# Will this change to a Trainium2 kernel pass its check?

The kernel runs 3 model parts in a row (siglip, confl, internlm) on the 8 cores of one Trainium2 chip. It is written with Tile and Bass and kept as a source tree under src/, which a build step joins into one file. The check builds it, runs it in the instruction-level simulator with the race detector on, and compares the outputs with a reference. The source before the change passes.

## The change

~~~diff
--- a/src/common/plan.py
+++ b/src/common/plan.py
@@ -31,10 +31,12 @@
     yield chain(67776, 86272, ("hI", [128, 8, 128], BF), ("it1", [128, 384], F), ("it2", [128, 384], F), ("rot", [128, 384], F), ("vN", [128, 128], BF),
                 ("snew", [128, 2], F), ("qb", [128, 256], BF), ("qI", [128, 128, 2], BF), ("sT", [128, 256], F), ("im", [128, 4], F), ("isum", [128, 8], F),
                 ("iP", [128, 2, 128], F), ("iPb", [128, 2, 128], BF), ("idiag", [128, 2, 128], BF), ("iPT", [128, 128, 2], BF), ("mixI", [128, 256], BF))
-    yield chain(86272, 119936, ("sw_qkv", [128, 3, 9, 144], BF), ("sw_o", [72, 2, 1152], BF), ("sw_up", [128, 9, 538], BF), ("sw_down", [128, 5, 1152], BF))
-    yield chain(86272, 119936, ("vC", [128, 128, 128], BF))
-    yield chain(119936, 167040, ("cw_f1up", [128, 8, 512], BF), ("cw_f1down", [128, 4, 1024], BF), ("cw_qkv", [128, 3, 8, 128], BF), ("cw_o", [128, 1, 1024], BF),
+    yield chain(94880, 128480, ("sw_qkv", [128, 3, 9, 144], BF), ("sw_o", [72, 2, 1152], BF), ("sw_up", [128, 9, 538], BF), ("sw_down", [128, 5, 1152], BF))
+    yield chain(86272, 102656, ("vC0", [128, 64, 128], BF))
+    yield chain(102656, 110848, ("iw_o", [128, 2, 2048], BF))
+    yield chain(112096, 128480, ("vC1", [128, 64, 128], BF))
+    yield chain(128480, 175584, ("cw_f1up", [128, 8, 512], BF), ("cw_f1down", [128, 4, 1024], BF), ("cw_qkv", [128, 3, 8, 128], BF), ("cw_o", [128, 1, 1024], BF),
                 ("cw_pw1", [128, 2, 8, 128], BF), ("cw_pw2", [128, 1, 1024], BF), ("cw_f2up", [128, 8, 512], BF), ("cw_f2down", [128, 4, 1024], BF))
-    yield chain(119936, 144512, ("iw_qkv", [128, 16, 512], BF), ("iw_o", [128, 2, 2048], BF))
-    yield chain(167040, SLAB, ("kTc", [128, 128, 128], BF), ("kst", [128, 2, 16, 128], BF), ("ics", [128, 2, 64], BF))
+    yield chain(128480, 144864, ("iw_qkv", [128, 16, 512], BF))
+    yield chain(175584, SLAB, ("kTc", [128, 128, 128], BF), ("ics", [128, 2, 64], BF))
 
--- a/src/common/sems.py
+++ b/src/common/sems.py
@@ -1,9 +1,9 @@
 LOCAL = """up_pe up_act dn_pe dn_act dn_dve
 at_s at_m at_e at_p at_t at_c at_v at_x
-con_pool con_dve con_rows fin fin2 res_in vec_in2 n1_dve n1_pe n1_evd n1_act qk_pe qk_dve qk_act v_pe v_act v_dve res_pe res_act
+con_pool con_dve con_rows fin fin1 fin2 res_in vec_in2 n1_dve n1_pe n1_evd n1_act qk_pe qk_dve qk_act v_pe v_act v_dve res_pe res_act
 vec_in cst_dve cst_pool vec_pe vec_dve rot_pe rot_dve rot_act tab_pe tab_dve
 glu_pe glu_act glu_dve cv_pe cv_dve cv_tr cv_act
-sent kt_pe kt_act il_pe il_dve il_act fold_dve il_fold fold_pe fold_pool hand_pe y_dve""".split()
+sent kt_pe kt_act il_pe il_dve il_act fold_dve il_fold fold_pe fold_w hand_pe y_dve""".split()
 HALVES = ["own_pe", "own_dve"]
 REMOTE = ["gat0", "gat1", "sct0", "sct1", "conv", "yout", "last", "free"]
 class Sems:
--- /dev/null
+++ b/src/common/warm.py
@@ -0,0 +1,4 @@
+def warm(nc, a, n, bank):
+    for _ in range(n):
+        nc.tensor.matmul(a.f32(bank), a["ident"][:, :], a["noise"][:, :], start=True, stop=True, skip_group_check=True)
+
--- a/src/internlm/keys.py
+++ b/src/internlm/keys.py
@@ -1,14 +1,14 @@
 from src.internlm import plan
 GROUP = 8
 def chunk(nc, a, s, stream, c, banks):
-    t, st = nc.tensor, a["kst"][:, c % 2, :, :]
+    t = nc.tensor
     t.wait_ge(*stream.at(plan.KEYS + c))
     for i in range(2):
         ps, n = a.b16(banks[i]), 2 * c + i
         if n > 1:
             t.wait_ge(s.kt_act, n - 1)
         for b in range(GROUP):
-            x = t.transpose(ps[:, b * 128 : b * 128 + 128], st[:, GROUP * i + b, :], a["ident"][:, :])
+            x = t.transpose(ps[:, b * 128 : b * 128 + 128], a["kTc"][:, GROUP * n + b, :], a["ident"][:, :])
         x.then_inc(s.kt_pe, 1)
         nc.scalar.wait_ge(s.kt_pe, n + 1)
         nc.scalar.copy(a["kTc"][:, GROUP * n : GROUP * n + GROUP, :].rearrange("p b s -> p (b s)"), ps).then_inc(s.kt_act, 1)
--- a/src/internlm/mix.py
+++ b/src/internlm/mix.py
@@ -8,9 +8,10 @@
     t.matmul(ps, a["vN"][:, :], a["idiag"][:, :, :].rearrange("p g b -> p (g b)"), start=True, stop=False, skip_group_check=True)
     t.wait_ge(s.il_dve, 7)
     for b in range(B):
-        if b % plan.VB == 0:
-            t.wait_ge(*stream.at(plan.VALS + b // plan.VB))
-        x = t.matmul(out[:, b, :], a["vC"][:, b, :], a["iPT"][:, b, :], start=False, stop=b == B - 1, skip_group_check=True)
+        part, c = b // 64, b % 64
+        if c % plan.VB == 0:
+            t.wait_ge(*stream.at((plan.VALS2 if part else plan.VALS) + c // plan.VB))
+        x = t.matmul(out[:, b, :], a[f"vC{part}"][:, c, :], a["iPT"][:, b, :], start=False, stop=b == B - 1, skip_group_check=True)
     x.then_inc(s.il_pe, 1)
     nc.vector.wait_ge(s.il_pe, 7)
     nc.vector.tensor_copy(a["mixI"][:, :], ps).then_inc(s.il_dve, 1)
--- a/src/internlm/plan.py
+++ b/src/internlm/plan.py
@@ -1,20 +1,21 @@
 KEYS = 32
 VALS = KEYS + 8
-W = VALS + 4
-WO, ICOS, ISIN = range(W + 6, W + 9)
+W = VALS + 2
+VALS2 = W + 6
+WO, ICOS, ISIN = range(VALS2 + 2, VALS2 + 5)
 KB, VB = 16, 32
 def vectors(vec, ins):
     for i in range(2):
         vec.columns(f"ilm_g{i}", ins["internlm_g_a"][1024 * i : 1024 * i + 1024])
-def keys(nc, a, s, stream, ins, c):
-    if c > 1:
-        nc.sync.wait_ge(s.kt_pe, 2 * (c - 1))
+def keys(nc, a, stream, ins):
     src = ins["internlm_k_past"].rearrange("b k s e -> s (b k) e")
-    stream.load(nc.sync, KEYS + c, a["kst"][:, c % 2, :, :], src[:, KB * c : KB * c + KB, :])
-def values(nc, a, stream, ins):
+    for c in range(8):
+        stream.load(nc.sync, KEYS + c, a["kTc"][:, KB * c : KB * c + KB, :], src[:, KB * c : KB * c + KB, :])
+def values(nc, a, stream, ins, part):
     src = ins["internlm_v_past"].rearrange("b k s e -> s (b k) e")
-    for c in range(4):
-        stream.load(nc.sync, VALS + c, a["vC"][:, VB * c : VB * c + VB, :], src[:, VB * c : VB * c + VB, :])
+    for c in range(2):
+        lo = 64 * part + VB * c
+        stream.load(nc.sync, (VALS2 if part else VALS) + c, a[f"vC{part}"][:, VB * c : VB * c + VB, :], src[:, lo : lo + VB, :])
 def weights(nc, a, stream, ins):
     lo, i = 0, W
     for n in ("w_q", "w_k", "w_v"):
--- a/src/internlm/qkv.py
+++ b/src/internlm/qkv.py
@@ -6,12 +6,12 @@
 ALU = mybir.AluOpType
 AX = mybir.AxisListType
 def fold(nc, a, s, stream, gains):
-    p = nc.gpsimd
+    v = nc.vector
     for i in range(6):
-        p.wait_ge(*stream.at(plan.W + i))
+        v.wait_ge(*stream.at(plan.W + i))
     for c in range(K):
         w = a["iw_qkv"][:, c, :]
-        x = p.tensor_scalar(w, w, gains(c // 8)[:, c % 8 : c % 8 + 1], None, ALU.mult)
+        x = v.tensor_scalar(w, w, gains(c // 8)[:, c % 8 : c % 8 + 1], None, ALU.mult)
     x.then_inc(s.il_fold, 1)
 def project(nc, a, s, arrived, hook):
     t, v, hI = nc.tensor, nc.vector, a["hI"]
--- a/src/schedule.py
+++ b/src/schedule.py
@@ -13,8 +13,9 @@
 from src.siglip import layer as siglip
 from src.siglip import plan as splan
 BF = mybir.dt.bfloat16
-LATER = ("y2", "mixI")
-LAST = "vN idiag iPT vC mixI iw_o part0 recv0 perm y1_1 sel y2"
+TAIL = "hI it1 it2 rot vN snew qb qI sT im isum iP iPb idiag iPT hall1 ident ident32 ics iw_qkv kTc xown recv0 sel selg brow st mv tot nw gout gsum eps y1_0 y1_1"
+LAST = "vN idiag iPT vC0 vC1 mixI iw_o part0 recv0 perm y1_1 sel y2"
+LATER = "y2 mixI y1_0 hI it1 it2 rot vN snew qb qI sT im isum iP iPb idiag iPT".split()
 def prologue(nc, a, s, stream, ins, vs, vc):
     splan.vectors(vs, ins)
     splan.load(nc, a, stream, ins)
@@ -28,23 +29,16 @@
     iplan.vectors(vc, ins)
     vc.close()
     cplan.load(nc, a, stream, ins, pid)
-    nc.tensor.wait_ge(s.con_dve, 1)
-    nc.tensor.wait_ge(s.vec_in, 16 * len(vs.loads))
-    g = vs.col["g_m"]
-    vectors.finish(nc, a, vs, a["colS"], a["rowS"], a["vecS"], 7, (s.vec_in, 16 * len(vs.loads)), (s.vec_pe, 0), (s.vec_dve, 0), ((g, g + 9),))
-    nc.scalar.wait_ge(s.vec_dve, 1)
-    nc.vector.wait_ge(s.vec_dve, 1)
-def later_loads(nc, a, s, stream, ins, vc):
     nc.sync.wait_ge(s.con_rows, 2)
     vectors.load(nc.sync, vc, a["colC"], a["rowC"], s.vec_in2)
-    for c in range(8):
-        iplan.keys(nc, a, s, stream, ins, c)
-        if c == 2:
-            nc.sync.wait_ge(s.dn_pe, 24)
-            iplan.values(nc, a, stream, ins)
-            nc.sync.wait_ge(s.dn_pe, 32)
-            iplan.weights(nc, a, stream, ins)
-    nc.sync.wait_ge(s.dn_pe, 40)
+    iplan.keys(nc, a, stream, ins)
+    nc.tensor.wait_ge(s.con_dve, 1)
+def later_loads(nc, a, s, stream, ins):
+    nc.sync.wait_ge(s.v_pe, 4)
+    iplan.values(nc, a, stream, ins, 0)
+    nc.sync.wait_ge(s.gat[1], 48)
+    iplan.weights(nc, a, stream, ins)
+    iplan.values(nc, a, stream, ins, 1)
     iplan.last(nc, a, stream, ins)
 def blocks(nc, a, s, stream, vs, vc, full):
     S, C = (lambda n: a["vecS"][:, vs.col[n] :]), (lambda n: a["vecC"][:, vc.col[n] :])
@@ -54,7 +48,13 @@
     got = lambda h, k, row, factor: chain.collect(nc, a, s, h, k, cplan.ROW[row][1], factor, stream.at(cplan.ROW[row][0]))
     take = lambda h: chain.handover(nc, a, s, h, 1, 288, stream.at(splan.BD))
     go = lambda h, k, n: chain.settle(nc, a, s, h, k, C(f"g_{n}"), C(f"b_{n}"))
-    siglip.start(nc, a, s, stream, raw("b_a"), raw("g_a"), S("b_q"))
+    loaded, g = (s.vec_in, 16 * len(vs.loads)), vs.col["g_m"]
+    def finish():
+        vectors.finish(nc, a, vs, a["colS"], a["rowS"], a["vecS"], 7, loaded, (s.vec_pe, 0), (s.vec_dve, 0), ((g, g + 9),))
+        nc.scalar.wait_ge(s.vec_dve, 1)
+        nc.vector.wait_ge(s.vec_dve, 1)
+        nc.tensor.wait_ge(s.vec_dve, 1)
+    siglip.start(nc, a, s, stream, loaded, raw("b_a"), raw("g_a"), S("b_q"), finish)
     siglip.mixes(nc, a, s, stream)
     gains = [(vc.col[n], vc.col[n] + 8) for n in cplan.GAINS + ("ilm_g0", "ilm_g1")] + [(vc.col["g_dw"], vc.col["g_dw"] + 1)]
     vectors.finish(nc, a, vc, a["colC"], a["rowC"], a["vecC"], 4, (s.vec_in2, 16 * len(vc.loads)), (s.vec_pe, 1), (s.vec_dve, 1), gains)
@@ -64,11 +64,12 @@
         key(h)
         siglip.collect(nc, a, s, stream, h)
         siglip.spread(nc, a, s, h, S("g_m"), S("b_m"))
+    key(2)
     up_bias = a["vecS"][:, vs.col["b_up"] : vs.col["b_up"] + 4], S("b_up_t")
     siglip.up(nc, a, s, stream, 0, up_bias)
     tables.expand(nc, a, s, stream, C("taps"))
     siglip.down(nc, a, s, stream, 0)
-    nc.tensor.wait_ge(s.kt_act, 4)
+    nc.tensor.wait_ge(s.kt_act, 6)
     tables.turn(nc, a, s, stream)
     siglip.up(nc, a, s, stream, 1, up_bias)
     take(0)
@@ -85,22 +86,23 @@
     got(1, 2, "b_f1down", 0.5)
     go(1, 2, "a")
     cqkv.rotate(nc, a, s, 0)
+    cqkv.project(nc, a, s, stream, 1, 3, 32, C1)
+    cqkv.rotate(nc, a, s, 1)
+    nc.gpsimd.wait_ge(s.gat[1], 48)
     for h in range(2):
         outputs.send(nc, s, full[0], a[f"y0_{h}"][:, :], h, s.yout)
-    cqkv.project(nc, a, s, stream, 1, 3, 32, C1)
-    cqkv.rotate(nc, a, s, 1)
     attn.run(nc, a, s, stream, 8, 4, 32, {})
     for h in range(2):
-        key(2 + h)
+        key(3 + h)
         got(h, 3, "b_o", 1.0)
         go(h, 3, "c")
-    key(4)
     nc.tensor.wait_ge(s.dn_act, 20)
     nc.tensor.wait_ge(s.dn_dve, 20)
     for h in range(2):
         conv.glu(nc, a, s, stream, h, 4, C1)
     nc.tensor.wait_ge(s.kt_act, 10)
     conv.taps(nc, a, s)
+    iqkv.fold(nc, a, s, stream, lambda t: C(f"ilm_g{t}"))
     conv.norm(nc, a, s, C1)
     for h in range(2):
         conv.project(nc, a, s, stream, h, 40 + 4 * h)
@@ -110,25 +112,27 @@
         got(h, 4, "b_pw2", 1.0)
         go(h, 4, "f2")
     key(7)
-    iqkv.fold(nc, a, s, stream, lambda t: C(f"ilm_g{t}"))
     up2 = lambda j, h: ff.up(nc, a, s, stream, h, "f2", 18 + 4 * j, 5, C("b_f2up"), cplan.F2UP)
     down2 = lambda j, h, *hooks: ff.down(nc, a, s, stream, h, "f2", 18 + 4 * j, 48 + 4 * j, cplan.F2DOWN, hooks)
     up2(0, 1)
     down2(0, 1)
     up2(1, 0)
     got(1, 5, "b_f2down", 0.5)
-    def finish():
+    def last_norm():
         chain.mean(nc, a, s, 1, 5)
         chain.final(nc, a, s, 1, 5)
-    down2(1, 0, finish)
+    down2(1, 0, last_norm)
     spread.run(nc, a, s, 3, 11)
-    iqkv.project(nc, a, s, 6, lambda: got(0, 5, "b_f2down", 0.5))
+    nc.gpsimd.wait_ge(s.gat[1], 96)
+def tail(nc, a, s, stream, full):
+    got = lambda: chain.collect(nc, a, s, 0, 5, cplan.ROW["b_f2down"][1], 0.5, stream.at(cplan.B_F2))
+    outputs.send(nc, s, full[1], a["y1_1"][:, :], 1, s.yout)
+    iqkv.project(nc, a, s, 6, got)
     chain.mean(nc, a, s, 0, 5)
     iqkv.rotate(nc, a, s, stream)
     chain.final(nc, a, s, 0, 5)
-    for j, h in enumerate((1, 0)):
-        nc.gpsimd.wait_ge(s.y_dve, 3 + j)
-        outputs.send(nc, s, full[1], a[f"y1_{h}"][:, :], h, s.yout)
+    nc.gpsimd.wait_ge(s.y_dve, 4)
+    outputs.send(nc, s, full[1], a["y1_0"][:, :], 0, s.yout)
     scores.cached(nc, a, s)
     scores.softmax(nc, a, s)
 def run(tc, ins, outs):
@@ -140,15 +144,19 @@
     s, stream = Sems(tc), Stream(tc)
     vs, vc = vectors.Vectors(), vectors.Vectors()
     full = [nc.dram_tensor(f"full{i}", list(o.shape), BF) for i, o in enumerate(outs)]
-    with tc.tile_critical(name="layers", done={(s.fin, 1): a.listed(None, range(8), LATER) + [full[0][:, :], full[1][:, :]]}):
+    with tc.tile_critical(name="blocks", done={(s.fin, 1): a.listed(None, range(8), LATER) + [full[0][:, :]]}):
         prologue(nc, a, s, stream, ins, vs, vc)
-        later_loads(nc, a, s, stream, ins, vc)
+        later_loads(nc, a, s, stream, ins)
         blocks(nc, a, s, stream, vs, vc, full)
-        nc.sync.wait_ge(s.il_dve, 7)
-        nc.sync.wait_ge(s.y_dve, 4)
-        nc.sync.wait_ge(s.yout, 16 * 16)
+        for sem, n in ((s.gat[1], 96), (s.y_dve, 3), (s.yout, 16 * 8), (s.il_dve, 1), (s.dn_act, 28), (s.dn_dve, 28), (s.up_act, 26), stream.at(iplan.ISIN)):
+            nc.sync.wait_ge(sem, n)
         nc.sync.nop().then_inc(s.fin, 1)
     outputs.store(nc.sync, outs[0], full[0])
+    with tc.tile_critical(name="tail", done={(s.fin1, 1): a.listed(TAIL, (0, 1, 2, 3, 4, 5)) + [full[1][:, :]]}):
+        tail(nc, a, s, stream, full)
+        for sem, n in ((s.il_dve, 7), (s.yout, 16 * 16)):
+            nc.sync.wait_ge(sem, n)
+        nc.sync.nop().then_inc(s.fin1, 1)
     outputs.store(nc.sync, outs[1], full[1])
     with tc.tile_critical(name="last", done={(s.fin2, 1): a.listed(LAST, (0, 1, 2, 3, 5, 6)) + [full[2][:, :]]}):
         mix.values(nc, a, s, stream)
--- a/src/siglip/layer.py
+++ b/src/siglip/layer.py
@@ -4,18 +4,23 @@
 from src.siglip.config import D, DH, FF, K, W
 ACT = mybir.ActivationFunctionType
 O_PIECES = 12
-def start(nc, a, s, stream, bias, gain, rows):
-    qkv.fold(nc, a, s, stream, bias, gain)
+def start(nc, a, s, stream, loaded, bias, gain, rows, finish):
+    nc.tensor.wait_ge(*loaded)
+    qkv.fold(nc, a, s, stream, bias)
     entry.residual(nc, a, s)
     for pair in range(2):
         for j in range(2):
             entry.statistics(nc, a, 2 * pair + j, stream.at(plan.X0 + 2 * pair + j))
         entry.normalize(nc, a, s, pair)
         if pair == 0:
-            qkv.biases(nc, a, s, rows)
+            nc.vector.wait_ge(*loaded)
+            qkv.scale(nc, a, s, gain)
         for j in range(2):
             entry.turn(nc, a, s, 2 * pair + j)
             entry.keep(nc, a, s, 2 * pair + j)
+        if pair == 0:
+            finish()
+            qkv.biases(nc, a, s, rows)
         qkv.keys(nc, a, s, pair)
     qkv.keep(nc, a, s)
     qkv.values(nc, a, s)
--- a/src/siglip/qkv.py
+++ b/src/siglip/qkv.py
@@ -4,7 +4,7 @@
 ALU = mybir.AluOpType
 ACT = mybir.ActivationFunctionType
 BANKS = (4, 7, 5, 6)
-def fold(nc, a, s, stream, bias, gain):
+def fold(nc, a, s, stream, bias):
     t, w, ps = nc.tensor, a["sw_qkv"], a.f32(4, 6)
     for i in range(3):
         t.wait_ge(*stream.at(plan.WQ + i))
@@ -13,9 +13,11 @@
             for c in range(K):
                 x = t.matmul(out, w[:, i, c, hd * DH : hd * DH + DH], bias[:, c : c + 1], start=c == 0, stop=c == K - 1, skip_group_check=True)
         x.then_inc(s.fold_pe, 1)
-        nc.gpsimd.wait_ge(s.fold_pe, i + 1)
-        g = gain.unsqueeze(2).broadcast_to([128, K, QKV])
-        nc.gpsimd.tensor_tensor(w[:, i, :, :], w[:, i, :, :], g, ALU.mult).then_inc(s.fold_pool, 1)
+def scale(nc, a, s, gain):
+    w = a["sw_qkv"]
+    for i in range(3):
+        nc.vector.wait_ge(s.fold_pe, i + 1)
+        nc.vector.tensor_tensor(w[:, i, :, :], w[:, i, :, :], gain.unsqueeze(2).broadcast_to([128, K, QKV]), ALU.mult).then_inc(s.fold_w, 1)
 def biases(nc, a, s, rows):
     nc.vector.wait_ge(s.fold_pe, 3)
     nc.vector.tensor_tensor(a["qkvb"][0:DH, :], a.f32(4, 6)[0:DH, :], rows[0:DH, 0:6], ALU.add).then_inc(s.fold_dve, 1)
@@ -28,7 +30,7 @@
         t.wait_ge(s.res_act, 2)
     for g in range(4):
         i, hd = g // 2, g % 2
-        t.wait_ge(s.fold_pool, i + 1)
+        t.wait_ge(s.fold_w, i + 1)
         ps = a.f32(BANKS[g])[0:DH, h * 256 : h * 256 + 256]
         for c in range(K):
             x = t.matmul(ps, w[:, i, c, hd * DH : hd * DH + DH], h1[:, c, h * 256 : h * 256 + 256], start=c == 0, stop=c == K - 1, skip_group_check=True)
@@ -45,7 +47,7 @@
             nc.vector.tensor_scalar(a["qT"][0:DH, hd, :], ps, b, SCALE, ALU.add, ALU.mult).then_inc(s.qk_dve, 1)
 def values(nc, a, s):
     t, h1, w = nc.tensor, a["h1"], a["sw_qkv"]
-    t.wait_ge(s.fold_pool, 3)
+    t.wait_ge(s.fold_w, 3)
     for u in range(4):
         ps = a.f32(u, QKV)
         for c in range(K):
~~~

## Review

The diff splits the layers section of src/schedule.py into blocks and tail, sends y1 in tail, and moves loads and folds within blocks. This read is to find out what order the unchanged lines give around those hunks: what stands ahead of later_loads on the sync queue.

~~~text
$ cat -n src/schedule.py | sed -n '16,95p'
16	LATER = ("y2", "mixI")
17	LAST = "vN idiag iPT vC mixI iw_o part0 recv0 perm y1_1 sel y2"
18	def prologue(nc, a, s, stream, ins, vs, vc):
19	    splan.vectors(vs, ins)
20	    splan.load(nc, a, stream, ins)
21	    nc.scalar.wait_ge(s.con_rows, 1)
22	    vectors.load(nc.scalar, vs, a["colS"], a["rowS"], s.vec_in)
23	    consts.make(nc, a, s)
24	    pid = nc.sync.partition_id()
25	    entry.residual_load(nc, a, s, ins, pid)
26	    splan.load_rest(nc, a, stream, ins)
27	    cplan.vectors(vc, ins, pid)
28	    iplan.vectors(vc, ins)
29	    vc.close()
30	    cplan.load(nc, a, stream, ins, pid)
31	    nc.tensor.wait_ge(s.con_dve, 1)
32	    nc.tensor.wait_ge(s.vec_in, 16 * len(vs.loads))
33	    g = vs.col["g_m"]
34	    vectors.finish(nc, a, vs, a["colS"], a["rowS"], a["vecS"], 7, (s.vec_in, 16 * len(vs.loads)), (s.vec_pe, 0), (s.vec_dve, 0), ((g, g + 9),))
35	    nc.scalar.wait_ge(s.vec_dve, 1)
36	    nc.vector.wait_ge(s.vec_dve, 1)
37	def later_loads(nc, a, s, stream, ins, vc):
38	    nc.sync.wait_ge(s.con_rows, 2)
39	    vectors.load(nc.sync, vc, a["colC"], a["rowC"], s.vec_in2)
40	    for c in range(8):
41	        iplan.keys(nc, a, s, stream, ins, c)
42	        if c == 2:
43	            nc.sync.wait_ge(s.dn_pe, 24)
44	            iplan.values(nc, a, stream, ins)
45	            nc.sync.wait_ge(s.dn_pe, 32)
46	            iplan.weights(nc, a, stream, ins)
47	    nc.sync.wait_ge(s.dn_pe, 40)
48	    iplan.last(nc, a, stream, ins)
49	def blocks(nc, a, s, stream, vs, vc, full):
50	    S, C = (lambda n: a["vecS"][:, vs.col[n] :]), (lambda n: a["vecC"][:, vc.col[n] :])
51	    C1 = lambda n: C(n)[:, 0:1]
52	    raw = lambda n: a["colS"][:, vs.col[n] : vs.col[n] + 9]
53	    key = lambda c: keys.chunk(nc, a, s, stream, c, (4, 7))
54	    got = lambda h, k, row, factor: chain.collect(nc, a, s, h, k, cplan.ROW[row][1], factor, stream.at(cplan.ROW[row][0]))
55	    take = lambda h: chain.handover(nc, a, s, h, 1, 288, stream.at(splan.BD))
56	    go = lambda h, k, n: chain.settle(nc, a, s, h, k, C(f"g_{n}"), C(f"b_{n}"))
57	    siglip.start(nc, a, s, stream, raw("b_a"), raw("g_a"), S("b_q"))
58	    siglip.mixes(nc, a, s, stream)
59	    gains = [(vc.col[n], vc.col[n] + 8) for n in cplan.GAINS + ("ilm_g0", "ilm_g1")] + [(vc.col["g_dw"], vc.col["g_dw"] + 1)]
60	    vectors.finish(nc, a, vc, a["colC"], a["rowC"], a["vecC"], 4, (s.vec_in2, 16 * len(vc.loads)), (s.vec_pe, 1), (s.vec_dve, 1), gains)
61	    nc.tensor.wait_ge(s.vec_dve, 2)
62	    nc.vector.wait_ge(s.res_act, 2)
63	    for h in range(2):
64	        key(h)
65	        siglip.collect(nc, a, s, stream, h)
66	        siglip.spread(nc, a, s, h, S("g_m"), S("b_m"))
67	    up_bias = a["vecS"][:, vs.col["b_up"] : vs.col["b_up"] + 4], S("b_up_t")
68	    siglip.up(nc, a, s, stream, 0, up_bias)
69	    tables.expand(nc, a, s, stream, C("taps"))
70	    siglip.down(nc, a, s, stream, 0)
71	    nc.tensor.wait_ge(s.kt_act, 4)
72	    tables.turn(nc, a, s, stream)
73	    siglip.up(nc, a, s, stream, 1, up_bias)
74	    take(0)
75	    siglip.down(nc, a, s, stream, 1, (lambda: go(0, 1, "f1"),))
76	    up1 = lambda h: ff.up(nc, a, s, stream, h, "f1", 10 + 4 * h, 2, C("b_f1up"), cplan.F1UP)
77	    down1 = lambda h, *hooks: ff.down(nc, a, s, stream, h, "f1", 10 + 4 * h, 24 + 4 * h, cplan.F1DOWN, hooks)
78	    up1(0)
79	    take(1)
80	    down1(0, lambda: go(1, 1, "f1"))
81	    up1(1)
82	    got(0, 2, "b_f1down", 0.5)
83	    down1(1, lambda: go(0, 2, "a"))
84	    cqkv.project(nc, a, s, stream, 0, 3, 32, C1)
85	    got(1, 2, "b_f1down", 0.5)
86	    go(1, 2, "a")
87	    cqkv.rotate(nc, a, s, 0)
88	    for h in range(2):
89	        outputs.send(nc, s, full[0], a[f"y0_{h}"][:, :], h, s.yout)
90	    cqkv.project(nc, a, s, stream, 1, 3, 32, C1)
91	    cqkv.rotate(nc, a, s, 1)
92	    attn.run(nc, a, s, stream, 8, 4, 32, {})
93	    for h in range(2):
94	        key(2 + h)
95	        got(h, 3, "b_o", 1.0)
~~~

The lines show sync loading vectors behind con_rows 2 and the first three key chunks ahead of any dn_pe wait, then values behind dn_pe 24, weights behind dn_pe 32 and iplan.last behind dn_pe 40; the rest of blocks and run lie past line 95. The diff moves offsets in src/common/plan.py. Which tiles share bytes 86272 to 175584, what is SLAB, and does chain check the limits?

~~~text
$ cat -n src/common/plan.py | sed -n '1,75p'
1	from concourse import mybir
2	BF, F = mybir.dt.bfloat16, mybir.dt.float32
3	SLAB = 208896
4	def chain(o, end, *items):
5	    out = {}
6	    for name, shape, dtype in items:
7	        n = 4 if dtype == F else 2
8	        for s in shape[1:]:
9	            n *= s
10	        out[name] = (o, shape, dtype)
11	        o += -(-n // 32) * 32
12	    assert o <= end, (items[0][0], o, end)
13	    return out
14	def tables():
15	    yield chain(0, 2176, ("ident", [128, 128], BF), ("sel", [128, 2, 32], BF), ("gsum", [128, 128], F), ("selg", [4, 128], BF), ("perm", [128, 128], BF),
16	                ("fold", [128, 32], F), ("ident32", [128, 128], F), ("eps", [128, 4], F))
17	    yield chain(2176, 11072, ("colS", [128, 48], BF), ("colC", [128, 96], BF), ("rowS", [128, 128], BF), ("rowC", [128, 128], BF), ("vecS", [128, 64], F), ("vecC", [128, 128], F),
18	                ("brow", [4, 8, 288], BF), ("gout", [128, 2, 256], F), ("qkvb", [128, 6], F))
19	    yield chain(11072, 22528, ("xown", [128, 2, 288], F), ("xn0", [128, 288], BF), ("xn1", [128, 288], BF), ("tmp0", [128, 288], F), ("tmp1", [128, 288], F),
20	                ("xt0", [128, 288], BF), ("xt1", [128, 288], BF), ("hsend0", [128, 288], BF), ("hsend1", [128, 288], BF), ("st", [128, 2, 6], F),
21	                ("mv", [128, 2, 2], F), ("tot", [128, 2, 4], F), ("nw", [128, 2, 2, 4], F), ("y0_0", [128, 288], BF), ("y0_1", [128, 288], BF), ("y1_0", [128, 256], BF), ("y1_1", [128, 256], BF), ("y2", [128, 256], BF))
22	    yield chain(22528, 55296, ("hall0", [128, 8, 288], BF), ("hall1", [128, 8, 288], BF), ("part0", [128, 2, 1152], BF), ("part1", [128, 2, 1152], BF),
23	                ("recv0", [128, 2, 1152], BF), ("recv1", [128, 2, 1152], BF), ("hid0", [128, 5, 256], BF), ("hid1", [128, 5, 256], BF))
24	    yield chain(22528, 50176, ("h1", [128, 9, 512], BF), ("xnat", [128, 4, 1152], BF), ("xn1_0", [128, 1152], BF), ("xn1_1", [128, 1152], BF),
25	                ("st1", [128, 4, 3, 6], F), ("mv1", [128, 4, 2], F), ("nx1", [128, 2, 2], F), ("nw1", [128, 2, 2, 2], F), ("x64", [64, 1152], BF))
26	    yield chain(55296, 67776, ("qT", [128, 2, 512], BF), ("kT", [128, 2, 512], BF), ("V", [128, 4, 144], BF), ("P", [128, 3, 512], BF),
27	                ("PT", [128, 2, 512], BF), ("mixT", [128, 2, 512], BF), ("sm", [128, 4, 4], F))
28	    yield chain(67776, 86272, ("cs", [128, 2, 4, 32], BF), ("cexp", [128, 8, 128], BF), ("cosT", [128, 512], BF), ("sinT", [128, 512], BF), ("swap", [128, 128], BF),
29	                ("diag", [128, 15, 128], BF), ("uT", [128, 526], BF), ("qraw", [128, 512], BF), ("kraw", [128, 512], BF), ("vraw", [128, 2, 256], BF), ("rt", [128, 2, 256], F),
30	                ("sig", [128, 2, 256], F), ("cst", [128, 4, 6], F), ("cmv", [128, 4, 2], F), ("csq", [128, 2, 4], F), ("ctot", [128, 2, 4], F), ("cstall", [128, 8, 8], F), ("cn", [128, 4, 128], BF))
31	    yield chain(67776, 86272, ("hI", [128, 8, 128], BF), ("it1", [128, 384], F), ("it2", [128, 384], F), ("rot", [128, 384], F), ("vN", [128, 128], BF),
32	                ("snew", [128, 2], F), ("qb", [128, 256], BF), ("qI", [128, 128, 2], BF), ("sT", [128, 256], F), ("im", [128, 4], F), ("isum", [128, 8], F),
33	                ("iP", [128, 2, 128], F), ("iPb", [128, 2, 128], BF), ("idiag", [128, 2, 128], BF), ("iPT", [128, 128, 2], BF), ("mixI", [128, 256], BF))
34	    yield chain(86272, 119936, ("sw_qkv", [128, 3, 9, 144], BF), ("sw_o", [72, 2, 1152], BF), ("sw_up", [128, 9, 538], BF), ("sw_down", [128, 5, 1152], BF))
35	    yield chain(86272, 119936, ("vC", [128, 128, 128], BF))
36	    yield chain(119936, 167040, ("cw_f1up", [128, 8, 512], BF), ("cw_f1down", [128, 4, 1024], BF), ("cw_qkv", [128, 3, 8, 128], BF), ("cw_o", [128, 1, 1024], BF),
37	                ("cw_pw1", [128, 2, 8, 128], BF), ("cw_pw2", [128, 1, 1024], BF), ("cw_f2up", [128, 8, 512], BF), ("cw_f2down", [128, 4, 1024], BF))
38	    yield chain(119936, 144512, ("iw_qkv", [128, 16, 512], BF), ("iw_o", [128, 2, 2048], BF))
39	    yield chain(167040, SLAB, ("kTc", [128, 128, 128], BF), ("kst", [128, 2, 16, 128], BF), ("ics", [128, 2, 64], BF))
~~~

SLAB is 208896 and chain asserts each end. The placement leaves iw_o over sw_o and sw_up, vC1 over sw_up and sw_down, iw_qkv over cw_f1up and cw_f1down; who ends reads is open. The diff moves outputs.send across the sections; on which queue does it go, and what does it wait for?

~~~text
$ cat -n src/common/outputs.py | sed -n '1,40p'
1	def send(nc, s, full, src, h, sem):
2	    w = src.shape[1]
3	    for g in range(4):
4	        out = full[256 * h : 256 * h + 256, w * g : w * g + w].rearrange("(u r i) w -> r u i w", u=2, r=8)
5	        part = src[32 * g : 32 * g + 32, :].rearrange_multi_partition("(u i) w -> u i w", u=2)
6	        nc.gpsimd.remote_dma_broadcast_einops(out, part, remote_sem=sem, local_sem=s.sent, repeat="R u i w -> S R u i w")
7	def send_blocks(nc, s, full, src, sem):
8	    out = full.rearrange("(r i) (q w) -> r i q w", r=8, q=8)
9	    part = src.rearrange_multi_partition("(q i) w -> q i w", q=8)
10	    nc.gpsimd.remote_dma_broadcast_einops(out, part, remote_sem=sem, local_sem=s.sent, repeat="R q i w -> S R i q w")
11	def store(eng, out, full):
12	    view = lambda t: t.rearrange("(p r) c -> p (r c)", p=128)
13	    eng.dma_start(out=view(out), in_=view(full))
~~~

Placement alone does not close the overlaps, and outputs.send is still to be judged against the rest of the schedule. What do lines 95 to 170 of src/schedule.py add about the tail, the waits at the end of the section, and the last section?

~~~text
$ cat -n src/schedule.py | sed -n '95,170p'
95	        got(h, 3, "b_o", 1.0)
96	        go(h, 3, "c")
97	    key(4)
98	    nc.tensor.wait_ge(s.dn_act, 20)
99	    nc.tensor.wait_ge(s.dn_dve, 20)
100	    for h in range(2):
101	        conv.glu(nc, a, s, stream, h, 4, C1)
102	    nc.tensor.wait_ge(s.kt_act, 10)
103	    conv.taps(nc, a, s)
104	    conv.norm(nc, a, s, C1)
105	    for h in range(2):
106	        conv.project(nc, a, s, stream, h, 40 + 4 * h)
107	    nc.tensor.wait_ge(s.cv_dve, 4)
108	    for j, h in enumerate((1, 0)):
109	        key(5 + j)
110	        got(h, 4, "b_pw2", 1.0)
111	        go(h, 4, "f2")
112	    key(7)
113	    iqkv.fold(nc, a, s, stream, lambda t: C(f"ilm_g{t}"))
114	    up2 = lambda j, h: ff.up(nc, a, s, stream, h, "f2", 18 + 4 * j, 5, C("b_f2up"), cplan.F2UP)
115	    down2 = lambda j, h, *hooks: ff.down(nc, a, s, stream, h, "f2", 18 + 4 * j, 48 + 4 * j, cplan.F2DOWN, hooks)
116	    up2(0, 1)
117	    down2(0, 1)
118	    up2(1, 0)
119	    got(1, 5, "b_f2down", 0.5)
120	    def finish():
121	        chain.mean(nc, a, s, 1, 5)
122	        chain.final(nc, a, s, 1, 5)
123	    down2(1, 0, finish)
124	    spread.run(nc, a, s, 3, 11)
125	    iqkv.project(nc, a, s, 6, lambda: got(0, 5, "b_f2down", 0.5))
126	    chain.mean(nc, a, s, 0, 5)
127	    iqkv.rotate(nc, a, s, stream)
128	    chain.final(nc, a, s, 0, 5)
129	    for j, h in enumerate((1, 0)):
130	        nc.gpsimd.wait_ge(s.y_dve, 3 + j)
131	        outputs.send(nc, s, full[1], a[f"y1_{h}"][:, :], h, s.yout)
132	    scores.cached(nc, a, s)
133	    scores.softmax(nc, a, s)
134	def run(tc, ins, outs):
135	    nc = tc.nc
136	    ins = {n: t[(slice(None),) * len(t.shape)] for n, t in ins.items()}
137	    a = Arena(nc, plan.SLAB)
138	    for table in plan.tables():
139	        a.place(table)
140	    s, stream = Sems(tc), Stream(tc)
141	    vs, vc = vectors.Vectors(), vectors.Vectors()
142	    full = [nc.dram_tensor(f"full{i}", list(o.shape), BF) for i, o in enumerate(outs)]
143	    with tc.tile_critical(name="layers", done={(s.fin, 1): a.listed(None, range(8), LATER) + [full[0][:, :], full[1][:, :]]}):
144	        prologue(nc, a, s, stream, ins, vs, vc)
145	        later_loads(nc, a, s, stream, ins, vc)
146	        blocks(nc, a, s, stream, vs, vc, full)
147	        nc.sync.wait_ge(s.il_dve, 7)
148	        nc.sync.wait_ge(s.y_dve, 4)
149	        nc.sync.wait_ge(s.yout, 16 * 16)
150	        nc.sync.nop().then_inc(s.fin, 1)
151	    outputs.store(nc.sync, outs[0], full[0])
152	    outputs.store(nc.sync, outs[1], full[1])
153	    with tc.tile_critical(name="last", done={(s.fin2, 1): a.listed(LAST, (0, 1, 2, 3, 5, 6)) + [full[2][:, :]]}):
154	        mix.values(nc, a, s, stream)
155	        mix.project(nc, a, s, stream)
156	        mix.collect(nc, a, s, 7)
157	        outputs.send_blocks(nc, s, full[2], a["y2"][:, :], s.last)
158	        nc.gpsimd.wait_ge(s.sent, 16 * (1 + 12 + 12 + 16 + 1 + 1))
159	        nc.gpsimd.wait_ge(s.last, 16)
160	        nc.gpsimd.nop().then_inc(s.fin2, 1)
161	    outputs.store(nc.sync, outs[2], full[2])
~~~

outputs.send is on gpsimd, has no wait, and adds to yout for y0 and y1 alike. The old end waits for all 16 times 16; the diff waits at 16 times 8 while y1_1 of other cores can follow. Which lines of src wait on or add to yout, sent, gat, free and fold_pool?

~~~text
$ grep -rnE 'yout|\bsent\b|s\.gat|s\.free|fold_pool|fold_dve|local_sem|\.sct' src
src/schedule.py:89:        outputs.send(nc, s, full[0], a[f"y0_{h}"][:, :], h, s.yout)
src/schedule.py:131:        outputs.send(nc, s, full[1], a[f"y1_{h}"][:, :], h, s.yout)
src/schedule.py:149:        nc.sync.wait_ge(s.yout, 16 * 16)
src/schedule.py:158:        nc.gpsimd.wait_ge(s.sent, 16 * (1 + 12 + 12 + 16 + 1 + 1))
src/internlm/mix.py:30:    exchange.scatter(nc, s, flat(a["recv0"]).unsqueeze(1), part.unsqueeze(1), s.sct[0])
src/internlm/mix.py:36:    t.wait_ge(s.sct[0], ARRIVE * round_)
src/internlm/spread.py:24:    exchange.gather(nc, s, a["hall1"][:, :, 0:256], hs, s.gat[1])
src/internlm/qkv.py:18:    v.wait_ge(s.gat[1], ARRIVE * arrived)
src/internlm/qkv.py:19:    nc.scalar.wait_ge(s.gat[1], ARRIVE * arrived)
src/common/outputs.py:6:        nc.gpsimd.remote_dma_broadcast_einops(out, part, remote_sem=sem, local_sem=s.sent, repeat="R u i w -> S R u i w")
src/common/outputs.py:10:    nc.gpsimd.remote_dma_broadcast_einops(out, part, remote_sem=sem, local_sem=s.sent, repeat="R q i w -> S R i q w")
src/common/mlp.py:7:    t.wait_ge(s.gat[h], ARRIVE * arrived)
src/common/own.py:12:    t.wait_ge(s.sct[h], ARRIVE * (k + 1))
src/common/exchange.py:3:    return nc.gpsimd.remote_dma_broadcast_einops(out, src, remote_sem=sem, local_sem=s.sent, repeat="R p f -> S p R f")
src/common/exchange.py:5:    return nc.gpsimd.remote_dma_broadcast_einops(out, src, remote_sem=sem, local_sem=s.sent, rearrange="R (S i) u f -> S (R i) u f")
src/common/exchange.py:7:    i = nc.gpsimd.remote_sem_update_broadcast(sem, s.sent, release=list(bufs))
src/common/sems.py:6:sent kt_pe kt_act il_pe il_dve il_act fold_dve il_fold fold_pe fold_pool hand_pe y_dve""".split()
src/common/sems.py:8:REMOTE = ["gat0", "gat1", "sct0", "sct1", "conv", "yout", "last", "free"]
src/common/sems.py:17:        self.gat, self.sct = (self.gat0, self.gat1), (self.sct0, self.sct1)
src/confl/ff.py:14:    exchange.scatter(nc, s, a[f"recv{h}"][:, :, 0:D], a[f"part{h}"][:, :, 0:D], s.sct[h])
src/confl/chain.py:24:    exchange.gather(nc, s, a[f"hall{h}"][:, :, 0:W], a[f"hsend{h}"][:, 0:W], s.gat[h])
src/confl/conv.py:14:    t.wait_ge(s.gat[h], ARRIVE * arrived)
src/confl/qkv.py:12:    t.wait_ge(s.gat[h], ARRIVE * arrived)
src/siglip/layer.py:33:    exchange.credit(nc, s, s.free, *(a[n][:] for n in ("recv0", "recv1", "hall0", "hall1")))
src/siglip/layer.py:34:    nc.gpsimd.wait_ge(s.free, exchange.ARRIVE)
src/siglip/layer.py:41:    exchange.scatter(nc, s, a[f"recv{h}"][:, :, :], a[f"part{h}"][:, :, :], s.sct[h])
src/siglip/layer.py:46:    exchange.gather(nc, s, a[f"hall{h}"][:, :, 0:W], a[f"hsend{h}"][:, 0:W], s.gat[h])
src/siglip/layer.py:56:    exchange.scatter(nc, s, a[f"recv{h}"][:, :, :], a[f"part{h}"][:, :, :], s.sct[h])
src/siglip/qkv.py:18:        nc.gpsimd.tensor_tensor(w[:, i, :, :], w[:, i, :, :], g, ALU.mult).then_inc(s.fold_pool, 1)
src/siglip/qkv.py:21:    nc.vector.tensor_tensor(a["qkvb"][0:DH, :], a.f32(4, 6)[0:DH, :], rows[0:DH, 0:6], ALU.add).then_inc(s.fold_dve, 1)
src/siglip/qkv.py:27:        t.wait_ge(s.fold_dve, 1)
src/siglip/qkv.py:31:        t.wait_ge(s.fold_pool, i + 1)
src/siglip/qkv.py:48:    t.wait_ge(s.fold_pool, 3)
~~~

The list of yout, sent and gat uses bears on whether y1_1 from one core can add to yout on another core before all its y0 have landed. How do the pages describe the order of remote sends on one queue and a wait that several increments can meet?

~~~text
$ grep -rnE 'semaphore race|remote_dma_broadcast|remote_sem|in.order.*(queue|ring|remote)|ambiguous|different increments' docs
(library or docs, not printed)
~~~

The src list shows no wait on sent before the last section; docs/trainium-docs/engines/05-dma-engines.md line 425 says that, where descriptors share a queue on the same SDMA engine, the completion of a later one shows that an earlier one has finished reading, but does not prove its write. What do the libraries say of semaphore races between remote increments?

~~~text
$ grep -rnE '[Ss]emaphore.?[Rr]ace|SemRace|race detect|RaceDetect|different increments|happens.before|remote_sem:|vector clock' lib/concourse
(library or docs, not printed)
~~~

Whether the simulator counts same-queue order between remote sends as an ordering of increments stays open from the sent and yout list. What does the DMA page at line 425, which the grep of docs pointed to, say about the completion of one transfer with respect to another and its semaphore?

~~~text
$ cat -n docs/trainium-docs/engines/05-dma-engines.md | sed -n '418,436p'
(library or docs, not printed)
~~~

The DMA page says that putting two DMAs on one queue does not replace, for a second one that depends on the first, a wait on the first one's semaphore, whose full increment shows that its data has landed. The grep of lib pointed to SemaphoreRace at line 42 and sender clocks at 75 in lib/concourse/race_detector.pyi. Does the detector reject a wait whose count could be met by increments from several senders?

~~~text
$ cat -n lib/concourse/race_detector.pyi | sed -n '20,98p'
(library or docs, not printed)
~~~

Those lines name SemaphoreRace and completion proofs but state no rule for yout. The diff also puts key(2), with banks 4 and 7 per line 53 of src/schedule.py, directly before siglip.up, and changes start. Which banks and waits do start, collect, spread and up in src/siglip/layer.py use?

~~~text
$ cat -n src/siglip/layer.py | sed -n '1,75p'
1	from concourse import mybir
2	from src.common import attention, exchange, mlp, own
3	from src.siglip import entry, plan, qkv
4	from src.siglip.config import D, DH, FF, K, W
5	ACT = mybir.ActivationFunctionType
6	O_PIECES = 12
7	def start(nc, a, s, stream, bias, gain, rows):
8	    qkv.fold(nc, a, s, stream, bias, gain)
9	    entry.residual(nc, a, s)
10	    for pair in range(2):
11	        for j in range(2):
12	            entry.statistics(nc, a, 2 * pair + j, stream.at(plan.X0 + 2 * pair + j))
13	        entry.normalize(nc, a, s, pair)
14	        if pair == 0:
15	            qkv.biases(nc, a, s, rows)
16	        for j in range(2):
17	            entry.turn(nc, a, s, 2 * pair + j)
18	            entry.keep(nc, a, s, 2 * pair + j)
19	        qkv.keys(nc, a, s, pair)
20	    qkv.keep(nc, a, s)
21	    qkv.values(nc, a, s)
22	def mixes(nc, a, s, stream):
23	    q = lambda hd, t: a["qT"][0:DH, hd, t * 128 : t * 128 + 128]
24	    k = lambda hd: a["kT"][0:DH, hd, :]
25	    v = lambda c, hd: a["V"][:, c, hd * DH : hd * DH + DH]
26	    mix = lambda hd, h: a["mixT"][0:DH, hd, h * 256 : h * 256 + 256]
27	    bias = lambda hd: a["qkvb"][0:DH, 4 + hd : 5 + hd]
28	    nc.tensor.wait_ge(s.qk_dve, 2)
29	    nc.tensor.wait_ge(s.qk_act, 2)
30	    nc.tensor.wait_ge(s.v_act, 2)
31	    nc.tensor.wait_ge(s.v_dve, 2)
32	    nc.gpsimd.wait_ge(s.v_pe, 4)
33	    exchange.credit(nc, s, s.free, *(a[n][:] for n in ("recv0", "recv1", "hall0", "hall1")))
34	    nc.gpsimd.wait_ge(s.free, exchange.ARRIVE)
35	    attention.run(nc, a, s, 0, q, k, v, mix, bias, DH, 0, {5: lambda: project(nc, a, s, stream, 0)})
36	    project(nc, a, s, stream, 1)
37	def project(nc, a, s, stream, h):
38	    lhs = lambda m, u: a["mixT"][0:DH, m, h * 256 + u * 128 : h * 256 + u * 128 + 128]
39	    ready = [(s.at_x, 2 * h + 1), (s.at_x, 2 * h + 2)]
40	    mlp.down(nc, a, s, h, 6 * h, D, lhs, [DH, DH], a["sw_o"], ready, stream.at(plan.WO))
41	    exchange.scatter(nc, s, a[f"recv{h}"][:, :, :], a[f"part{h}"][:, :, :], s.sct[h])
42	def spread(nc, a, s, h, gain, bias):
43	    own.average(nc, a, s, h, 0, a["eps"][:, 0:2])
44	    own.normalize(nc, a, s, h, 0, W, gain, bias)
45	    nc.gpsimd.wait_ge(s.own_dve[h], 2)
46	    exchange.gather(nc, s, a[f"hall{h}"][:, :, 0:W], a[f"hsend{h}"][:, 0:W], s.gat[h])
47	def up(nc, a, s, stream, h, bias):
48	    cols = a["sw_up"][:, :, 0:512].rearrange("p c (q m) -> p c m q", m=4)
49	    w = lambda c, m: cols[:, c, m, :] if m < 4 else a["sw_up"][:, c, 512:538]
50	    mlp.up(nc, a, s, h, 5 * h, K, w, FF, ACT.Gelu_apprx_tanh, lambda m: bias[0][:, m : m + 1] if m < 4 else bias[1][:, 0:1], 1, stream.at(plan.UP))
51	def down(nc, a, s, stream, h, hooks=()):
52	    lhs = lambda m, u: a[f"hid{h}"][0 : FF[m], m, u * 128 : u * 128 + 128]
53	    ready = [(s.up_act, 5 * h + m + 1) for m in range(5)]
54	    nc.tensor.wait_ge(*stream.at(plan.DOWN_T))
55	    mlp.down(nc, a, s, h, O_PIECES + 6 * h, D, lhs, FF, a["sw_down"], ready, stream.at(plan.DOWN), hooks)
56	    exchange.scatter(nc, s, a[f"recv{h}"][:, :, :], a[f"part{h}"][:, :, :], s.sct[h])
57	def collect(nc, a, s, stream, h):
58	    own.total(nc, a, s, h, 0, W, a["brow"][:, 0, 0:W], stream.at(plan.BO))
59	    own.update(nc, a, s, h, 0, W)
~~~

The layer lines give no banks for up: it calls mlp.up, and down calls mlp.down. key(2) leaves copies of banks 4 and 7 running on the scalar engine, and the wait kt_act 6 comes after up and down. Which banks do mlp.up and mlp.down write, and after which waits?

~~~text
$ cat -n src/common/mlp.py | sed -n '1,60p'
1	from concourse import mybir
2	from src.common import tokens
3	from src.common.exchange import ARRIVE
4	ACT = mybir.ActivationFunctionType
5	def up(nc, a, s, h, n, K, w, sizes, func, bias, arrived, loaded):
6	    t, hall, hid = nc.tensor, a[f"hall{h}"], a[f"hid{h}"]
7	    t.wait_ge(s.gat[h], ARRIVE * arrived)
8	    t.wait_ge(*loaded)
9	    for m, rows in enumerate(sizes):
10	        ps = a.f32((n + m) % 2, 256)
11	        if n + m > 1:
12	            t.wait_ge(s.up_act, n + m - 1)
13	        for c in range(K):
14	            i = t.matmul(ps[0:rows, :], w(c, m), tokens.half(hall, c), start=c == 0, stop=c == K - 1)
15	        i.then_inc(s.up_pe, 1)
16	        nc.scalar.wait_ge(s.up_pe, n + m + 1)
17	        nc.scalar.activation(hid[0:rows, m, :], ps[0:rows, :], func, bias=bias(m)[0:rows, 0:1]).then_inc(s.up_act, 1)
18	def pieces(D):
19	    return [(u, lo, min(512, D - lo)) for u in range(2) for lo in range(0, D, 512)]
20	def down(nc, a, s, h, n, D, lhs, sizes, w, ready, loaded, hooks=()):
21	    t, part, hooks = nc.tensor, a[f"part{h}"], dict(enumerate(hooks))
22	    t.wait_ge(*loaded)
23	    for q, (u, lo, cols) in enumerate(pieces(D)):
24	        ps, (sem, eng) = a.f32(2 + q % 2, cols), ((s.dn_act, nc.scalar), (s.dn_dve, nc.vector))[q % 2]
25	        t.wait_ge(sem, (n + q) // 2)
26	        for m, rows in enumerate(sizes):
27	            if q == 0 or (u == 1 and lo == 0):
28	                t.wait_ge(*ready[m] if q == 0 else ready[-1])
29	            i = t.matmul(ps, lhs(m, u), w[0:rows, m, lo : lo + cols], start=m == 0, stop=m == len(sizes) - 1)
30	        i.then_inc(s.dn_pe, 1)
31	        eng.wait_ge(s.dn_pe, n + q + 1)
32	        (eng.copy if eng is nc.scalar else eng.tensor_copy)(part[:, u, lo : lo + cols], ps).then_inc(sem, 1)
33	        hooks.get(q, lambda: None)()
34	    done = (n + len(pieces(D))) // 2
35	    nc.gpsimd.wait_ge(s.dn_act, done)
36	    nc.gpsimd.wait_ge(s.dn_dve, done)
~~~

In start the diff moves biases behind the first turns and puts finish, with bank 7 per line 34 of src/schedule.py, before keys. Which banks and waits does the entry file under src/siglip hold?

~~~text
$ grep -rnE 'def |wait_ge|a\.(f32|b16)\(|then_inc|BANKS' src/siglip/entry.py
7:def statistics(nc, a, t, loaded):
9:    v.wait_ge(*loaded)
14:def normalize(nc, a, s, pair):
25:            v.wait_ge(s.n1_pe, 2 * j + 2)
26:        v.tensor_scalar(a[f"xn1_{j}"][:, :], a["xnat"][:, t, :], mv[:, t, 0:1], r[:, j : j + 1], ALU.subtract, ALU.mult).then_inc(s.n1_dve, 1)
27:def turn(nc, a, s, t):
29:    p.wait_ge(s.n1_dve, t + 1)
32:            p.wait_ge(sem, t - 1)
35:            i = p.transpose(a.b16(b + t % 2)[:, o : o + 128], xn[:, c, :], a["ident"][:, :])
36:        i.then_inc(s.n1_pe, 1)
37:def keep(nc, a, s, t):
39:    view = lambda b, n: a.b16(b + t % 2)[:, 0 : n * 128].rearrange("p (c t) -> p c t", c=n)
40:    nc.scalar.wait_ge(s.n1_pe, 2 * t + 1)
41:    nc.scalar.copy(out[:, 0:CUT, :], view(0, CUT)).then_inc(s.n1_act, 1)
42:    nc.vector.wait_ge(s.n1_pe, 2 * t + 2)
43:    nc.vector.tensor_copy(out[:, CUT:K, :], view(2, K - CUT)).then_inc(s.n1_evd, 1)
44:def residual_load(nc, a, s, ins, pid):
46:        nc.sync.dma_start(out=a["x64"][16 * t : 16 * t + 16, :], in_=ins["siglip_x"][bass.ds(pid * 16 + 128 * t, 16), :]).then_inc(s.res_in, 16)
47:def residual(nc, a, s):
48:    nc.tensor.wait_ge(s.res_in, 64)
50:        ps, r = a.f32(5 + h, W), slice(32 * h, 32 * h + 32)
53:        i.then_inc(s.res_pe, 1)
54:        nc.scalar.wait_ge(s.res_pe, h + 1)
55:        nc.scalar.copy(a["xown"][:, h, 0:W], ps).then_inc(s.res_act, 1)
~~~

src/siglip/entry.py shows residual on banks 5 and 6 and views taken at b + t % 2 for b of 0 or 2; mlp uses banks 0 to 3. The banks of key(2) and finish are therefore no likely fault. Open: section dependencies, gains on the vector engine, and the detector's rule for yout. Does the check reject the shared count?

## Verdict

1. The change adds a sync wait for yout at 16 times 8 in blocks and sends y1_1 in tail. Before, line 149 of src/schedule.py waited once, at 16 times 16, for y0 and y1 together.
2. src/common/outputs.py lines 1-6: each send makes four broadcasts on gpsimd, adding to the same remote yout and to local sent. The src grep shows sent awaited on line 158 alone.
3. The new gat[1] 96 wait likely shows that peers issued y0 earlier, not that it landed on a third core; by the DMA page, even for descriptors that share a queue on the same SDMA engine, a later completion does not prove an earlier write. A core's yout wait is on the count at that core, to which y0 and y1 sends both add. Another core may therefore reach 128 with y1_1 increments while a y0 is missing, and store full[0]. This weighs most: semaphore race.
4. key(2): banks 4 and 7. mlp.up uses banks 0 and 1, mlp.down 2 and 3; the up_act waits follow the scalar copies in order, closing it.
5. start: turn takes banks 0 to 3, residual 5 and 6; keys waits fold_dve, and the new vec_dve wait guards bank 7.
6. Placement: vC0 ends at 102656, where sw_qkv ends, and v_pe 4 likely ends its reads; gat[1] 48 likely ends those of the other overwritten weights. Open.
7. Tile's dependencies between sections were not read: open, weighed lower.

Forecast: semaphore race.

## The check

~~~text
tile_stack_siglip_confl_internlm.py: 36 modules, 1283 lines
E   concourse.bass_interp.WorkerRaceCondition: Worker process crashed during simulation: 2 (exit code 1), 3 (exit code 1), 4 (exit code 1), 5 (exit code 1), 6 (exit code 1), 7 (exit code 1), 8 (exit code 1)
E   Worker 2 raised bass_rust.SemaphoreRace: core 6 (I-3064) increments semaphore 172:yout from 144 to 146 and is ordered neither after SP's earlier waits for it nor after every update those waits counted: on hardware it may be what one of them saw instead.
E   (The other workers' errors are in this exception's `raised`, and on stderr.)
1 failed
~~~

## Finding the cause

The check answers yes: on worker 2, which is core 1, core 6 raises yout from 144 to 146, unordered with the earlier wait of the sync engine. A second remote count would keep the two outputs apart. How does src/common/sems.py allocate the names in REMOTE?

~~~text
$ cat -n src/common/sems.py | sed -n '1,30p'
1	LOCAL = """up_pe up_act dn_pe dn_act dn_dve
2	at_s at_m at_e at_p at_t at_c at_v at_x
3	con_pool con_dve con_rows fin fin1 fin2 res_in vec_in2 n1_dve n1_pe n1_evd n1_act qk_pe qk_dve qk_act v_pe v_act v_dve res_pe res_act
4	vec_in cst_dve cst_pool vec_pe vec_dve rot_pe rot_dve rot_act tab_pe tab_dve
5	glu_pe glu_act glu_dve cv_pe cv_dve cv_tr cv_act
6	sent kt_pe kt_act il_pe il_dve il_act fold_dve il_fold fold_pe fold_w hand_pe y_dve""".split()
7	HALVES = ["own_pe", "own_dve"]
8	REMOTE = ["gat0", "gat1", "sct0", "sct1", "conv", "yout", "last", "free"]
9	class Sems:
10	    def __init__(self, tc):
11	        for n in LOCAL:
12	            setattr(self, n, tc.alloc_semaphore(n))
13	        for n in HALVES:
14	            setattr(self, n, [tc.alloc_semaphore(f"{n}{h}") for h in range(2)])
15	        for n in REMOTE:
16	            setattr(self, n, tc.alloc_semaphore(n, fresh=True))
17	        self.gat, self.sct = (self.gat0, self.gat1), (self.sct0, self.sct1)
~~~

The reading of src/common/sems.py settles how a new remote name would be made. What remains is which lines of the changed source use yout, so that the y0 sends, the y1 sends and both waits can be split with no use left over.

~~~text
$ grep -rnE yout src
src/schedule.py:93:        outputs.send(nc, s, full[0], a[f"y0_{h}"][:, :], h, s.yout)
src/schedule.py:129:    outputs.send(nc, s, full[1], a["y1_1"][:, :], 1, s.yout)
src/schedule.py:135:    outputs.send(nc, s, full[1], a["y1_0"][:, :], 0, s.yout)
src/schedule.py:151:        for sem, n in ((s.gat[1], 96), (s.y_dve, 3), (s.yout, 16 * 8), (s.il_dve, 1), (s.dn_act, 28), (s.dn_dve, 28), (s.up_act, 26), stream.at(iplan.ISIN)):
src/schedule.py:157:        for sem, n in ((s.il_dve, 7), (s.yout, 16 * 16)):
src/common/sems.py:8:REMOTE = ["gat0", "gat1", "sct0", "sct1", "conv", "yout", "last", "free"]
~~~

Those lines give every use of yout in src. The check's message came from one worker, and the other errors are said to be on stderr. Do the other workers in check.log report the same semaphore and the same kind of increment, or a second fault?

~~~text
$ grep -rnE 'Race|increments semaphore|Worker [0-9]+ raised|Deadlock|yout' check.log
29:bass_rust.SemaphoreRace: SP (I-3057) waits for semaphore $172 yout >= 128, which can be met by core 3 (I-1990) (incremented it to 2), core 3 (I-1991) (incremented it to 4), core 3 (I-1992) (incremented it to 6), core 3 (I-1993) (incremented it to 8), core 3 (I-1994) (incremented it to 10), core 3 (I-1995) (increment
45:bass_rust.SemaphoreRace: core 6 (I-3064) increments semaphore 172:yout from 144 to 146 and is ordered neither after SP's earlier waits for it nor after every update those waits counted: on hardware it may be what one of them saw instead.
61:bass_rust.SemaphoreRace: core 6 (I-3064) increments semaphore 172:yout from 144 to 146 and is ordered neither after SP's earlier waits for it nor after every update those waits counted: on hardware it may be what one of them saw instead.
77:bass_rust.SemaphoreRace: core 4 (I-3064) increments semaphore 172:yout from 144 to 146 and is ordered neither after SP's earlier waits for it nor after every update those waits counted: on hardware it may be what one of them saw instead.
93:bass_rust.SemaphoreRace: core 6 (I-3064) increments semaphore 172:yout from 144 to 146 and is ordered neither after SP's earlier waits for it nor after every update those waits counted: on hardware it may be what one of them saw instead.
109:bass_rust.SemaphoreRace: core 6 (I-3064) increments semaphore 172:yout from 144 to 146 and is ordered neither after SP's earlier waits for it nor after every update those waits counted: on hardware it may be what one of them saw instead.
125:bass_rust.SemaphoreRace: core 6 (I-3064) increments semaphore 172:yout from 144 to 146 and is ordered neither after SP's earlier waits for it nor after every update those waits counted: on hardware it may be what one of them saw instead.
139:E   concourse.bass_interp.WorkerRaceCondition: Worker process crashed during simulation: 2 (exit code 1), 3 (exit code 1), 4 (exit code 1), 5 (exit code 1), 6 (exit code 1), 7 (exit code 1), 8 (exit code 1)
140:E   Worker 2 raised bass_rust.SemaphoreRace: core 6 (I-3064) increments semaphore 172:yout from 144 to 146 and is ordered neither after SP's earlier waits for it nor after every update those waits counted: on hardware it may be what one of them saw instead.
~~~

The other workers in check.log also name yout: line 29 says the sync wait for 128 can be met by several increments, and the rest name an increment from 144 to 146. Lines 93, 129, 135, 151 and 157 hold the uses. Does the kernel pass when y1 counts on a remote semaphore of its own?

The message names semaphore yout, the sync engine's waits on it, and core 6 raising it from 144 to 146. Line 93 of src/schedule.py sends y0 with yout, and lines 129 and 135 send y1_1 and y1_0 with the same one. The change put a first wait, yout at 16 times 8, on line 151, while line 157 waits for 16 times 16. A sender likely enters tail after its own wait on line 151, which is on the count at that sender, not at the receiver. Its y1_1 increments can then reach a core whose wait for 128 is unmet, in place of a missing y0. The gat[1] wait at 96 likely shows issue of y0, not landing. Line 151 set the fault off, with the shared count.

~~~diff
--- a/src/common/sems.py
+++ b/src/common/sems.py
@@ -5,7 +5,7 @@
 glu_pe glu_act glu_dve cv_pe cv_dve cv_tr cv_act
 sent kt_pe kt_act il_pe il_dve il_act fold_dve il_fold fold_pe fold_w hand_pe y_dve""".split()
 HALVES = ["own_pe", "own_dve"]
-REMOTE = ["gat0", "gat1", "sct0", "sct1", "conv", "yout", "last", "free"]
+REMOTE = ["gat0", "gat1", "sct0", "sct1", "conv", "yout", "yout1", "last", "free"]
 class Sems:
     def __init__(self, tc):
         for n in LOCAL:
--- a/src/schedule.py
+++ b/src/schedule.py
@@ -126,13 +126,13 @@
     nc.gpsimd.wait_ge(s.gat[1], 96)
 def tail(nc, a, s, stream, full):
     got = lambda: chain.collect(nc, a, s, 0, 5, cplan.ROW["b_f2down"][1], 0.5, stream.at(cplan.B_F2))
-    outputs.send(nc, s, full[1], a["y1_1"][:, :], 1, s.yout)
+    outputs.send(nc, s, full[1], a["y1_1"][:, :], 1, s.yout1)
     iqkv.project(nc, a, s, 6, got)
     chain.mean(nc, a, s, 0, 5)
     iqkv.rotate(nc, a, s, stream)
     chain.final(nc, a, s, 0, 5)
     nc.gpsimd.wait_ge(s.y_dve, 4)
-    outputs.send(nc, s, full[1], a["y1_0"][:, :], 0, s.yout)
+    outputs.send(nc, s, full[1], a["y1_0"][:, :], 0, s.yout1)
     scores.cached(nc, a, s)
     scores.softmax(nc, a, s)
 def run(tc, ins, outs):
@@ -154,7 +154,7 @@
     outputs.store(nc.sync, outs[0], full[0])
     with tc.tile_critical(name="tail", done={(s.fin1, 1): a.listed(TAIL, (0, 1, 2, 3, 4, 5)) + [full[1][:, :]]}):
         tail(nc, a, s, stream, full)
-        for sem, n in ((s.il_dve, 7), (s.yout, 16 * 16)):
+        for sem, n in ((s.il_dve, 7), (s.yout1, 16 * 8)):
             nc.sync.wait_ge(sem, n)
         nc.sync.nop().then_inc(s.fin1, 1)
     outputs.store(nc.sync, outs[1], full[1])
~~~

The build likely accepts one more remote semaphore. yout then counts y0 alone and yout1 counts y1 alone, each to 128, so both semaphore race reports should vanish and the outputs likely match the reference. A fault hidden behind the early stop, likely in the section dependencies, remains possible.

~~~text
tile_stack_siglip_confl_internlm.py: 36 modules, 1283 lines
Relative error of output 0 in the simulator: 3.739e-03
Relative error of output 1 in the simulator: 5.089e-03
Relative error of output 2 in the simulator: 6.544e-03
1 passed
~~~

The fix was run again with one part left out at a time (lines of the changed kernel):
- src/common/sems.py:8: needed; without it: E   AttributeError: 'common_sems__Sems' object has no attribute 'yout1'. Did you mean: 'yout'?
- src/schedule.py:129: needed; without it: E   concourse.bass_interp.WorkerRaceCondition: Worker process crashed during simulation: 1 (exit code 1), 2 (exit code 1), 3 (exit code 1), 4 (exit code 1), 5 (exit code 1), 6 (exit code 1), 7 (exit c
- src/schedule.py:135: needed; without it: E   concourse.bass_interp.WorkerRaceCondition: Worker process crashed during simulation: 1 (exit code 1), 2 (exit code 1), 4 (exit code 1), 5 (exit code 1), 6 (exit code 1), 8 (exit code 1)
- src/schedule.py:157: needed; without it: E   concourse.bass_interp.DeadlockException: Deadlock detected!

## Why

In the changed src/schedule.py, lines 93, 129 and 135 sent y0, y1_1 and y1_0 on one remote semaphore, yout, and line 151 put a sync wait for 16 times 8 before line 157's wait for 16 times 16. The run ended in SemaphoreRace: on worker 2, core 6's increment of yout from 144 to 146 was ordered neither after the sync engine's earlier waits nor after every update they counted. With y1 on yout1 and each count awaited at 128, the check passed; leaving line 129 or line 135 on yout brought back a WorkerRaceCondition, whose printed text names no semaphore. The runs do not isolate the gat[1] waits. Across these versions, one wait for the total of y0 and y1 held, a partial wait on their shared count failed, and separate counts, each awaited at its own total, held.

Read before the verdict: src/schedule.py:16-95, src/common/plan.py:1-75, src/common/outputs.py:1-40, src/schedule.py:95-170, docs/trainium-docs/engines/05-dma-engines.md:418-436, lib/concourse/race_detector.pyi:20-98, src/siglip/layer.py:1-75, src/common/mlp.py:1-60.
